# Will this change to a Trainium2 kernel pass its check?

The kernel runs 3 model parts in a row (bertb, ebf, cerebras) on the 8 cores of one Trainium2 chip. It is written with Tile and Bass and kept as a source tree under src/, which a build step joins into one file. The check builds it, runs it in the instruction-level simulator with the race detector on, and compares the outputs with a reference. The source before the change passes.

## The change

~~~diff
--- a/src/bertb/ffn.py
+++ b/src/bertb/ffn.py
@@ -1,14 +1,16 @@
 from src.bertb.config import BLOCKS, HIDDEN_BLOCKS, PART
-from src.common.linear import projecting
+from src.common.linear import products, projecting
 from src.common.norm import affine, normalize
 from src.common.world import Act, Alu
-def up(w, x1, vec, ring, hid):
-    w_up = w.stream["b.wup"]
-    def done(blocks, out):
+class Up:
+    def __init__(self, w, h, x1, vec, ring, hid):
+        self.w, self.h, self.vec, self.hid = w, h, vec, hid
+        w_up = w.stream["b.wup"]
+        pairs = lambda m: [(w_up[:, k, 128 * m:128 * (m + 1)], x1[:, h, k, :]) for k in range(BLOCKS)]
+        self.products = products(w, ring, HIDDEN_BLOCKS, PART, pairs)
+    def done(self, blocks, out):
         for i, m in enumerate(blocks):
-            w.nc.scalar.activation(hid[:, m, :, :].rearrange("p h t -> p (h t)"), out[:, i, :], Act.Gelu_apprx_tanh, bias=vec.col("b_up", m))
-    pairs = lambda m: [(w_up[:, k, 128 * m:128 * (m + 1)], x1[:, :, k, :]) for k in range(BLOCKS)]
-    yield from projecting(w, ring, HIDDEN_BLOCKS, 2 * PART, pairs, done)
+            self.w.nc.scalar.activation(self.hid[:, m, self.h, :], out[:, i, :], Act.Gelu_apprx_tanh, bias=self.vec.col("b_up", m))
 def down(w, h, hid, x1b, ring, z):
     w_down = w.stream["b.wdown"]
     def done(blocks, out):
--- a/src/bertb/plan.py
+++ b/src/bertb/plan.py
@@ -29,7 +29,7 @@
     Item("b.mixT", 1280, "b.att", "b.proj", 2),
     Item("b.recvab", 1280, "b.att", "b.proj"),
     Item("b.recvc", 1280, "b.att", "b.proj"),
-    Item("b.z", 960, "b.proj", "b.proj", 2),
+    Item("b.z", 960, "b.proj", "b.up", 2),
     Item("b.x1", 1920, "b.proj", "b.down"),
     Item("b.hid", 7680, "b.up", "b.down"),
     Item("b.x1b", 3840, "b.up", "b.down"),
@@ -37,6 +37,6 @@
     Item("b.y", 1920, "b.up", "c.in"),
     Item("b.all", 12288, "e.merge", "c.qkv", 2),
 ]
-for name, step in (("b10", "b.proj"), ("b11", "b.proj"), ("b20", "b.down"), ("b21", "b.down")):
-    ITEMS += norm_items(name, step, step, 6, 80)
+for h in range(2):
+    ITEMS += norm_items(f"b1{h}", "b.proj", "b.up", 6, 80) + norm_items(f"b2{h}", "b.down", "b.down", 6, 80)
 
--- a/src/bertb/tokens.py
+++ b/src/bertb/tokens.py
@@ -6,25 +6,37 @@
 def first(w, recv, own, vec):
     x1 = w.arena.tile("b.x1", [128, 2, BLOCKS, PART])
     z = [w.arena.tile("b.z", [128, BLOCKS, PART], copy=h) for h in range(2)]
-    products = [proj.proj(w, h, recv, own, vec, w.arena.ring(2 * h, 2 * h + 1), z[h]) for h in range(2)]
+    outputs = [proj.proj(w, h, recv, own, vec, w.arena.ring(2 * h, 2 * h + 1), z[h]) for h in range(2)]
     norms = [proj.norm(w, h, z[h], vec, w.arena.ring(4 + h, 6 + h), x1) for h in range(2)]
-    run(products[0])
-    next(products[1])
+    run(outputs[0])
+    next(outputs[1])
     next(norms[0])
-    run(products[1])
-    for h in (0, 1, 0, 1, 0, 1, 0, 1, 1):
-        w.warm(0.3, 3)
-        next(norms[h])
-    return x1
-def second(w, x1, vec, after):
+    run(outputs[1])
+    next(norms[0])
+    w.warm(0.6, 1)
+    next(norms[0])
+    next(norms[1])
+    w.warm(0.6, 1)
+    run(norms[0])
+    return x1, norms[1]
+def second(w, x1, rest, vec, after):
     hid = w.arena.tile("b.hid", [128, HIDDEN_BLOCKS, 2, PART])
     y = w.arena.tile("b.y", [128, 2, BLOCKS, PART])
     x1b = w.arena.tile("b.x1b", [128, 2, BLOCKS, PART], F32)
     z = [w.arena.tile("b.z2", [128, BLOCKS, PART], copy=h) for h in range(2)]
+    ups = [ffn.Up(w, h, x1, vec, w.arena.ring(0, 1, 2, 3), hid) for h in range(2)]
+    waiting = []
+    for product in ups[0].products:
+        waiting.append(product)
+        next(rest, None)
+    run(rest)
     w.table(GELU)
+    for product in waiting:
+        ups[0].done(*product)
     for k in range(BLOCKS):
         w.nc.vector.tensor_scalar(x1b[:, :, k, :], x1[:, :, k, :], vec.col("b_down", k), None, Alu.add)
-    run(ffn.up(w, x1, vec, w.arena.ring(0, 1, 2, 3), hid))
+    for product in ups[1].products:
+        ups[1].done(*product)
     w.table(EXP)
     run(ffn.down(w, 0, hid, x1b, w.arena.ring(4, 5), z[0]))
     norms = [chain(ffn.norm(w, h, z[h], vec, w.arena.ring(0, 1), y, warm=2 * h), after(h, y, 3 * h)) for h in range(2)]
--- a/src/common/linear.py
+++ b/src/common/linear.py
@@ -7,14 +7,17 @@
     for _ in projecting(w, ring, blocks, width, pairs, done):
         pass
 def projecting(w, ring, blocks, width, pairs, done, per=0):
+    for group, out in products(w, ring, blocks, width, pairs, per):
+        done(group, out)
+        yield
+def products(w, ring, blocks, width, pairs, per=0):
     per = per or 512 // width
     for first in range(0, blocks, per):
         group = range(first, min(first + per, blocks))
         out = ring.tile([128, len(group), width])
         for i, m in enumerate(group):
             chain(w.nc, out[:, i, :], pairs(m))
-        done(group, out)
-        yield
+        yield group, out
 def copy_out(w, out, in_):
     w.turn += 1
     if w.turn % 2:
--- a/src/ebf/gate.py
+++ b/src/ebf/gate.py
@@ -1,20 +1,38 @@
-from src.common.linear import chain, project
+from src.common.linear import chain
 from src.common.norm import affine, normalize
 from src.common.world import Act, Alu
 from src.ebf.config import BLOCKS, GATE_BLOCKS, NEAR, REACH, SEGMENTS, SPAN, TAPS, WIDE
 WIDTH = SEGMENTS * SPAN
 def near(ap):
     return ap.rearrange("p (s i) -> p s i", s=SEGMENTS)[:, :, REACH - 1:REACH - 1 + NEAR]
-def expand(w, hg, vec):
-    w_in = w.stream["e.win"]
-    halves = [w.arena.tile("e.both", [128, WIDE, WIDTH], copy=n) for n in range(2)]
-    def gelu(blocks, out):
-        for i, m in enumerate(blocks):
-            w.nc.scalar.activation(halves[m // WIDE][:, m % WIDE, :], out[:, i, :], Act.Gelu_apprx_tanh, bias=vec.col("b_in", m))
-    flat = lambda k: hg[:, k, :, :].rearrange("p s i -> p (s i)")
-    pairs = lambda m: [(w_in[:, k, 128 * m:128 * (m + 1)], flat(k)) for k in range(BLOCKS)]
-    project(w, w.arena.ring(0, 1, 2, 3), GATE_BLOCKS, WIDTH, pairs, gelu)
-    return halves
+EARLY = 4
+class Expand:
+    def __init__(self, w, hg, vec):
+        self.w, self.hg, self.vec = w, hg, vec
+        self.halves = [w.arena.tile("e.both", [128, WIDE, WIDTH], copy=n) for n in range(2)]
+        self.ring, self.early = w.arena.ring(*range(EARLY)), []
+    def product(self, out, m, part):
+        w_in = self.w.stream["e.win"]
+        chain(self.w.nc, part(out), [(w_in[:, k, 128 * m:128 * (m + 1)], part(self.hg[:, k, :, :])) for k in range(BLOCKS)])
+    def own(self):
+        inner = lambda ap: ap[:, :, REACH:SPAN - REACH]
+        for lo in range(0, 4 * EARLY, 4):
+            out = self.ring.tile([128, 4, SEGMENTS, SPAN])
+            self.early.append(out)
+            for i in range(4):
+                self.product(out[:, i, :, :], lo + i, inner)
+    def rest(self):
+        edges = lambda ap: ap.rearrange("p s (a b) -> p s a b", b=REACH)[:, :, 0:SPAN // REACH:SPAN // REACH - 1, :]
+        for lo in range(0, GATE_BLOCKS, 4):
+            early = lo // 4 < EARLY
+            out = self.early[lo // 4] if early else self.ring.tile([128, 4, SEGMENTS, SPAN])
+            for i in range(4):
+                self.product(out[:, i, :, :], lo + i, edges if early else lambda ap: ap)
+            for i in range(4):
+                m = lo + i
+                half = self.halves[m // WIDE][:, m % WIDE, :].rearrange("p (s i) -> p s i", s=SEGMENTS)
+                self.w.nc.scalar.activation(half, out[:, i, :, :], Act.Gelu_apprx_tanh, bias=self.vec.col("b_in", m))
+        return self.halves
 def contract(w, halves, diag, mask, vec, pair, ring):
     nc, w_out = w.nc, w.stream["e.wout"]
     keep, u = halves
--- a/src/ebf/hand_in.py
+++ b/src/ebf/hand_in.py
@@ -17,26 +17,28 @@
     w.nc.vector.tensor_copy(edge[:], groups[:, :, 0:8:7, :])
     edges = w.meeting.gather("e.edges", edge[:].rearrange("p g a b -> p (g a b)"))
     every = w.meeting.gather("e.every", mine[:].rearrange("p k t -> p (k t)"))
-    w.warm(4.5, 2)
     return edges, every
-def span(w, mine, edges, vec):
-    nc = w.nc
-    hg = w.arena.tile("e.hg", [128, BLOCKS, SEGMENTS, SPAN])
-    halo = w.arena.tile("e.halo", [128, GROUPS, 2, REACH])
-    groups = edges[:].rearrange("p r (g a b) -> p (r g) a b", a=2, b=REACH)
-    r = w.rank(nc.vector)
-    turn = 8 * GROUPS - 1
-    before = nc.s_assert_within((r * GROUPS + 7 * GROUPS - 1) % turn, 0, 7 * GROUPS)
-    after = nc.s_assert_within((r * GROUPS + GROUPS) % turn, 0, 7 * GROUPS)
-    for k in range(BLOCKS):
-        own = mine[:, k, :].rearrange("p (s i) -> p s i", s=SEGMENTS)
-        affine(w, hg[:, k, :, REACH:REACH + 32], own, vec.col("g_g", k), vec.col("b_g", k))
-    nc.vector.tensor_copy(halo[:, :, 0, :], groups[:, at(before, GROUPS), 1, :])
-    nc.vector.tensor_copy(halo[:, :, 1, :], groups[:, at(after, GROUPS), 0, :])
-    for k in range(BLOCKS):
-        out = hg[:, k, :, :].rearrange("p s (a b) -> p s a b", b=REACH)[:, :, 0:10:9, :]
-        affine(w, out, halo[:, SEGMENTS * k:SEGMENTS * (k + 1), :, :], vec.col("g_g", k), vec.col("b_g", k))
-    return hg
+class Span:
+    def __init__(self, w, vec):
+        self.w, self.vec = w, vec
+        self.tile = w.arena.tile("e.hg", [128, BLOCKS, SEGMENTS, SPAN])
+    def own(self, mine):
+        for k in range(BLOCKS):
+            own = mine[:, k, :].rearrange("p (s i) -> p s i", s=SEGMENTS)
+            affine(self.w, self.tile[:, k, :, REACH:REACH + 32], own, self.vec.col("g_g", k), self.vec.col("b_g", k))
+    def neighbours(self, edges):
+        nc = self.w.nc
+        halo = self.w.arena.tile("e.halo", [128, GROUPS, 2, REACH])
+        groups = edges[:].rearrange("p r (g a b) -> p (r g) a b", a=2, b=REACH)
+        r = self.w.rank(nc.vector)
+        turn = 8 * GROUPS - 1
+        before = nc.s_assert_within((r * GROUPS + 7 * GROUPS - 1) % turn, 0, 7 * GROUPS)
+        after = nc.s_assert_within((r * GROUPS + GROUPS) % turn, 0, 7 * GROUPS)
+        nc.vector.tensor_copy(halo[:, :, 0, :], groups[:, at(before, GROUPS), 1, :])
+        nc.vector.tensor_copy(halo[:, :, 1, :], groups[:, at(after, GROUPS), 0, :])
+        for k in range(BLOCKS):
+            out = self.tile[:, k, :, :].rearrange("p s (a b) -> p s a b", b=REACH)[:, :, 0:10:9, :]
+            affine(self.w, out, halo[:, SEGMENTS * k:SEGMENTS * (k + 1), :, :], self.vec.col("g_g", k), self.vec.col("b_g", k))
 def all_tokens(w, every, vec):
     ha = w.arena.tile("e.ha", [128, BLOCKS, PAD + TOKENS + PAD])
     w.nc.vector.memset(ha[:, :, 0:PAD + TOKENS + PAD:TOKENS + 1], 0.0)
--- a/src/ebf/load.py
+++ b/src/ebf/load.py
@@ -51,8 +51,8 @@
     def __init__(self, w, vec, name, key, taps):
         self.w, self.vec, self.key, self.taps = w, vec, key, taps
         self.tile = w.arena.tile(name, [128, taps * WIDE, 128])
-    def make(self, low, high):
+    def make(self, engine, low, high):
         for lo in range(low, high, 4):
             for n in (WIDE * j + b for j in range(self.taps) for b in range(lo, lo + 4)):
-                self.w.nc.gpsimd.tensor_scalar(self.tile[:, n, :], self.w.identity[:], self.vec.col(self.key, n), None, Alu.mult)
+                engine.tensor_scalar(self.tile[:, n, :], self.w.identity[:], self.vec.col(self.key, n), None, Alu.mult)
 
--- a/src/ebf/plan.py
+++ b/src/ebf/plan.py
@@ -28,9 +28,9 @@
     Item("e.ha", 9240, "e.in", "e.qkv"),
     Item("e.halo", 288, "e.in", "e.in"),
     Item("e.hg", 1440, "e.in", "e.in"),
-    Item("e.q", 816, "e.in", "e.att", 3),
-    Item("e.k", 1536, "e.in", "e.att", 3),
-    Item("e.v", 2304, "e.in", "e.att"),
+    Item("e.q", 816, "b.down", "e.att", 3),
+    Item("e.k", 1536, "b.down", "e.att", 3),
+    Item("e.v", 2304, "b.down", "e.att"),
     Item("e.s", 3072, "e.att", "e.att", 2),
     Item("e.p", 1536, "e.att", "e.att", 3),
     Item("e.pt", 1224, "e.att", "e.att", 2),
--- a/src/schedule.py
+++ b/src/schedule.py
@@ -77,19 +77,24 @@
     e_vec.turn(w.arena.ring(2))
     c_vec.turn(w.arena.ring(2))
     w.warm(4.2, 3)
-    x1 = b_tokens.first(w, recv, own, b_vec)
+    x1, rest = b_tokens.first(w, recv, own, b_vec)
     w.stream.advance("b.up")
     mine = e_hand_in.Mine(w)
     w.stream.advance("b.down")
-    y = b_tokens.second(w, x1, b_vec, mine.half)
+    y = b_tokens.second(w, x1, rest, b_vec, mine.half)
     edges, every = e_hand_in.start(w, mine.norm)
-    diag, diag3 = e_load.Diagonals(w, e_vec, "e.diag", "taps", TAPS), e_load.Diagonals(w, e_vec, "e.diag3", "merge_taps", MERGE_TAPS)
-    diag.make(0, WIDE)
-    diag3.make(0, 8)
+    span, diag = e_hand_in.Span(w, e_vec), e_load.Diagonals(w, e_vec, "e.diag", "taps", TAPS)
+    diag3 = e_load.Diagonals(w, e_vec, "e.diag3", "merge_taps", MERGE_TAPS)
+    span.own(mine.norm)
     heads = e_qkv.Heads(w)
+    diag.make(w.nc.vector, 0, 4)
+    diag.make(w.nc.gpsimd, 4, WIDE)
+    diag3.make(w.nc.gpsimd, 0, 8)
     w.table(GELU)
-    hg = e_hand_in.span(w, mine.norm, edges, e_vec)
-    halves = e_gate.expand(w, hg, e_vec)
+    expand = e_gate.Expand(w, span.tile, e_vec)
+    expand.own()
+    span.neighbours(edges)
+    halves = expand.rest()
     w.table(EXP)
     ha = e_hand_in.all_tokens(w, every, e_vec)
     w.stream.advance("e.qkv")
@@ -100,7 +105,7 @@
             next(filler)
     w.stream.advance("e.att")
     recv = e_attention.attention(w, heads, w.stream["e.bias"], e_vec, filler)
-    diag3.make(8, WIDE)
+    diag3.make(w.nc.gpsimd, 8, WIDE)
     run_rest(filler)
     w.warm(3, 0)
     xm = e_merge.residual(w, y, e_vec)
~~~

## Review

The change moves lifetimes in the plans of bertb and ebf, and the order of PSUM ring tiles. Which files exist in src/, so that the arena, ring and schedule code can be found?

~~~text
$ wc -l src/*
    1 src/NAME
   86 src/bertb/attention.py
    8 src/bertb/config.py
   23 src/bertb/ffn.py
   32 src/bertb/load.py
   16 src/bertb/out.py
   41 src/bertb/plan.py
   19 src/bertb/proj.py
   50 src/bertb/qkv.py
   34 src/bertb/tokens.py
  206 src/build.py
   18 src/cerebras/attention.py
   14 src/cerebras/config.py
   29 src/cerebras/ffn.py
   19 src/cerebras/hand_in.py
   20 src/cerebras/load.py
   14 src/cerebras/out.py
   45 src/cerebras/plan.py
   32 src/cerebras/proj.py
   25 src/cerebras/qkv.py
   76 src/common/arena.py
   64 src/common/attend.py
   17 src/common/consts.py
   43 src/common/exchange.py
   14 src/common/inboxes.py
   29 src/common/linear.py
   35 src/common/norm.py
   11 src/common/order.py
   10 src/common/rows.py
    7 src/common/steps.py
   54 src/common/stream.py
   42 src/common/vectors.py
   26 src/common/world.py
   19 src/ebf/attention.py
   16 src/ebf/config.py
   52 src/ebf/gate.py
   47 src/ebf/hand_in.py
   57 src/ebf/load.py
   27 src/ebf/merge.py
   23 src/ebf/mlp.py
   14 src/ebf/out.py
   58 src/ebf/plan.py
   17 src/ebf/proj.py
   41 src/ebf/qkv.py
   17 src/main.py
  128 src/schedule.py
 1676 total
~~~

The listing showed 45 Python files besides src/NAME, among them src/common/arena.py with 76 lines, which by its name likely places tiles. How does the arena turn the plan lifetimes into addresses, and what does ring() do with bank numbers?

~~~text
$ cat -n src/common/arena.py | sed -n '1,76p'
1	from dataclasses import dataclass
2	from random import Random
3	from src.common.steps import index
4	from src.common.world import BF16, F32
5	SBUF_BYTES = 206 * 1024
6	BANK = 2048
7	TRIES = 400
8	ALIGN = 64
9	@dataclass
10	class Item:
11	    name: str
12	    size: int
13	    first: str
14	    last: str
15	    copies: int = 1
16	    offset: int = -1
17	    def bytes(self):
18	        return -(-self.size // ALIGN) * ALIGN * self.copies
19	    def meets(self, other):
20	        return index(self.first) <= index(other.last) and index(other.first) <= index(self.last)
21	def layout(items):
22	    life = lambda i: index(i.last) - index(i.first) + 1
23	    orders = [lambda i, p=p: (-i.bytes() * life(i) ** p, index(i.first)) for p in (0, 0.25, 0.5, 0.75, 1, 1.5, 2)]
24	    orders += [lambda i, n=n: (i.bytes() < n, -life(i), -i.bytes()) for n in (2048, 4096, 8192, 16384)]
25	    orders += [lambda i, n=n: (i.bytes() < n, index(i.first), -i.bytes()) for n in (2048, 4096, 8192, 16384)]
26	    plans = [_first_fit(sorted(items, key=key)) for key in orders]
27	    dice = Random(1)
28	    for _ in range(TRIES):
29	        if min(plan[0] for plan in plans) <= SBUF_BYTES:
30	            break
31	        p = dice.random()
32	        shaken = {item.name: item.bytes() * life(item) ** p * (1 + dice.random()) for item in items}
33	        plans.append(_first_fit(sorted(items, key=lambda i: -shaken[i.name])))
34	    top, offsets = min(plans, key=lambda plan: plan[0])
35	    assert top <= SBUF_BYTES, f"the plan needs {top} bytes"
36	    for item in items:
37	        item.offset = offsets[item.name]
38	    return {item.name: item for item in items}
39	def _first_fit(items):
40	    placed, offsets, top = [], {}, 0
41	    for item in items:
42	        at = 0
43	        for other in sorted((o for o in placed if o.meets(item)), key=lambda o: offsets[o.name]):
44	            if at + item.bytes() <= offsets[other.name]:
45	                break
46	            at = max(at, offsets[other.name] + other.bytes())
47	        offsets[item.name] = at
48	        top = max(top, at + item.bytes())
49	        placed.append(item)
50	    return top, offsets
51	class Arena:
52	    def __init__(self, world, stack, items):
53	        self.items = layout(items)
54	        assert len(self.items) == len(items)
55	        self.pool = stack.enter_context(world.tc.sbuf_pool(name="arena", bufs=1))
56	        self.banks = stack.enter_context(world.tc.psum_pool(name="banks", bufs=1))
57	        self.made = 0
58	    def tile(self, name, shape, dtype=BF16, copy=0):
59	        item = self.items[name]
60	        size = 4 if dtype == F32 else 2
61	        for n in shape[1:]:
62	            size *= n
63	        assert size <= item.size and copy < item.copies, (name, size, item.size)
64	        self.made += 1
65	        step = -(-item.size // ALIGN) * ALIGN
66	        return self.pool.tile(shape, dtype, offset=item.offset + copy * step, name=f"{name.replace('.', '_')}_{self.made}")
67	    def ring(self, *starts):
68	        return Ring(self, starts)
69	class Ring:
70	    def __init__(self, arena, starts):
71	        self.arena, self.starts, self.turn = arena, starts, 0
72	    def tile(self, shape, dtype=F32):
73	        start = self.starts[self.turn % len(self.starts)]
74	        self.turn += 1
75	        self.arena.made += 1
76	        return self.arena.banks.tile(shape, dtype, offset=start * BANK, name=f"bank{start}_{self.arena.made}")
~~~

Lines 17 to 48 of arena.py place items by inclusive step ranges, and lines 58 to 76 pass explicit offsets for SBUF tiles and PSUM banks. How do the steps follow one another, so that the lifetimes can be compared?

~~~text
$ cat -n src/common/steps.py | sed -n '1,7p'
1	STEPS = (
2	    "b.in", "b.qkv", "b.att", "b.proj", "b.up", "b.down",
3	    "e.in", "e.qkv", "e.att", "e.gate", "e.proj", "e.merge", "e.mlp",
4	    "c.in", "c.qkv", "c.att", "c.proj", "c.up", "c.down",
5	)
6	def index(step):
7	    return STEPS.index(step)
~~~

steps.py lists 19 steps in order. In tokens.py of the diff, x1 and both z tiles are made in first, and norms use rings 4 + h and 6 + h. Which tiles does proj.norm make, how many yields does it have, and on which engines does it run?

~~~text
$ cat -n src/bertb/proj.py | sed -n '1,19p'
1	from src.bertb.config import BLOCKS, PART
2	from src.common.linear import projecting
3	from src.common.norm import affine, normalize
4	from src.common.world import Alu
5	def proj(w, h, recv, own, vec, ring, z):
6	    w_ab, w_c = w.stream["b.woab"], w.stream["b.woc"]
7	    def done(blocks, out):
8	        rows = slice(blocks[0], blocks[-1] + 1)
9	        ins = w.nc.vector.tensor_tensor(z[:, rows, :], out[:], own[:, h, rows, :], Alu.add)
10	        w.stream.hold(ins)
11	    def pairs(m):
12	        c = slice(128 * m, 128 * (m + 1))
13	        return [(w_ab[:, g, c], recv[0][:, 2 * g + h, :]) for g in range(4)] + [(w_c[:, g, c], recv[1][:, 2 * g + h, :]) for g in range(4)]
14	    yield from projecting(w, ring, BLOCKS, PART, pairs, done, per=3)
15	def norm(w, h, z, vec, ring, x1):
16	    yield from normalize(w, f"b1{h}", ring, z[:], z[:])
17	    for k in range(BLOCKS):
18	        affine(w, x1[:, h, k, :], z[:, k, :], vec.col("g_a", k), vec.col("b_a", k), act=k % 3 == 2)
19	    yield
~~~

proj.py line 16 runs normalize, imported from norm.py. Which tiles and yields does normalize have in norm.py?

~~~text
$ cat -n src/common/norm.py | sed -n '1,35p'
1	from src.common.arena import Item
2	from src.common.linear import chain
3	from src.common.world import Act, Alu, BF16, F32
4	def items(name, first, last, blocks, width):
5	    return [Item(name + ".sq", 2 * blocks * width, first, last), Item(name + ".log", 4 * width, first, last), Item(name + ".rstd", 2 * width, first, last)]
6	def normalize(w, name, ring, z, c, out=None, form=lambda ap: ap, warm=0):
7	    nc = w.nc
8	    blocks, width = z.shape[1], z.shape[2]
9	    size = 128.0 * blocks
10	    ones = w.ones[:]
11	    sums = ring.tile([128, width])
12	    chain(nc, sums[:], [(ones, z[:, k, :]) for k in range(blocks)])
13	    wide = lambda ap: ap[:, None, :].broadcast_to([128, blocks, width])
14	    nc.vector.scalar_tensor_tensor(c, wide(sums[:]), -1.0 / size, z, Alu.mult, Alu.add)
15	    yield
16	    squares = w.arena.tile(name + ".sq", [128, blocks, width])
17	    nc.vector.tensor_tensor(squares[:], c, c, Alu.mult)
18	    if warm:
19	        w.warm(1.2, warm)
20	    yield
21	    spread = ring.tile([128, width])
22	    chain(nc, spread[:], [(ones, squares[:, k, :]) for k in range(blocks)])
23	    log = w.arena.tile(name + ".log", [128, width], F32)
24	    rstd = w.arena.tile(name + ".rstd", [128, width])
25	    nc.scalar.activation(log[:], spread[:], Act.Ln, bias=w.eps[:], scale=1.0 / size)
26	    nc.scalar.activation(rstd[:], log[:], Act.Exp, scale=-0.5)
27	    if warm:
28	        w.warm(1.2, warm)
29	    yield
30	    nc.vector.tensor_tensor(c if out is None else out, form(c), form(wide(rstd[:])), Alu.mult)
31	    yield
32	def affine(w, out, n, gain, bias, act=False):
33	    if act:
34	        return w.nc.scalar.activation(out, n, Act.Identity, bias=bias, scale=gain)
35	    return w.nc.vector.tensor_scalar(out, n, gain, bias, Alu.mult, Alu.add)
~~~

proj.py and norm.py showed five yields in a norm, with b1 squares, log and rstd made at lines 16, 23 and 24, so norms[1] keeps four yields for second. When does Stream allocate a weight tile relative to its step?

~~~text
$ cat -n src/common/stream.py | sed -n '1,54p'
1	from dataclasses import dataclass
2	from src.common.arena import Item
3	from src.common.order import after
4	from src.common.world import BF16
5	RING = 6
6	PIECE_BYTES = 1 << 19
7	@dataclass
8	class Load:
9	    name: str
10	    key: str
11	    height: int
12	    columns: int
13	    first: str
14	    last: str
15	    rows: int = 128
16	    group: int = 0
17	    low: int = 0
18	    part: str = ""
19	    @property
20	    def when(self):
21	        return self.first + self.part
22	    def blocks(self):
23	        return self.height // (self.group or self.rows)
24	    def item(self):
25	        return Item(self.name, self.blocks() * self.columns * 2, self.first, self.last)
26	class Stream:
27	    def __init__(self, w, loads):
28	        self.w, self.waiting, self.tiles = w, list(loads), {}
29	        self.sems = [w.tc.alloc_semaphore(f"stream_{i}") for i in range(RING)]
30	        self.turn, self.held = 0, None
31	    def hold(self, ins):
32	        self.held = ins.ins
33	    def __getitem__(self, name):
34	        return self.tiles[name]
35	    def advance(self, step):
36	        for load in [x for x in self.waiting if x.when == step]:
37	            self.waiting.remove(load)
38	            self._issue(load)
39	    def _issue(self, load):
40	        blocks = load.blocks()
41	        t = self.w.arena.tile(load.name, [load.rows, blocks, load.columns], BF16)
42	        source = self.w.ins[load.key].rearrange("(k p) n -> p k n", k=blocks)[load.low:load.low + load.rows, :, :]
43	        per = max(1, min(blocks, PIECE_BYTES // (load.rows * load.columns * 2)))
44	        pieces = [slice(lo, min(lo + per, blocks)) for lo in range(0, blocks, per)]
45	        self.put(load.name, t, [(t[:, piece, :], source[:, piece, :]) for piece in pieces])
46	    def put(self, name, tile, copies, sources=()):
47	        sem = self.sems[self.turn % RING]
48	        self.turn += 1
49	        with self.w.tc.tile_critical(name="load_" + name.replace(".", "_"), done={(sem, 16 * len(copies)): [tile, *sources]}) as section:
50	            for out, in_ in copies:
51	                self.w.nc.sync.dma_start(out=out, in_=in_).then_inc(sem, 16)
52	        if self.held is not None:
53	            after(self.w.tc, section, self.held)
54	        self.tiles[name] = tile
~~~

stream.py lines 35 to 45 showed that advance allocates each load's tile at the moment the step is named, and b.down is named before second in schedule.py line 83. Which loads and items of bertb start at b.down, and what lifetimes do they have?

~~~text
$ cat -n src/bertb/plan.py | sed -n '1,41p'
1	from src.common.arena import Item
2	from src.common.norm import items as norm_items
3	from src.common.stream import Load
4	LOADS = [
5	    Load("b.wk", "bertb_w_k", 768, 192, "b.in", "b.qkv"),
6	    Load("b.wq", "bertb_w_q", 768, 192, "b.in", "b.qkv"),
7	    Load("b.wv", "bertb_w_v", 768, 192, "b.in", "b.qkv"),
8	    Load("b.woab", "bertb_w_o", 768, 768, "b.qkv", "b.proj", rows=128, group=192),
9	    Load("b.woc", "bertb_w_o", 768, 768, "b.qkv", "b.proj", rows=64, group=192, low=128),
10	    Load("b.wup", "bertb_w_up", 768, 3072, "b.qkv", "b.up"),
11	    Load("b.wdown", "bertb_w_down", 3072, 768, "b.qkv", "b.down"),
12	]
13	ITEMS = [load.item() for load in LOADS] + [
14	    Item("bh.rows", 256, "b.in", "b.in", 2),
15	    Item("bh.vec", 64, "b.in", "b.att"),
16	    Item("b.rows", 256, "b.in", "b.qkv", 2),
17	    Item("b.vec", 512, "b.in", "e.in"),
18	    Item("b.xn", 15360, "b.in", "b.in"),
19	    Item("b.xT", 15360, "b.in", "b.qkv"),
20	    Item("b.own", 3840, "b.qkv", "b.proj"),
21	    Item("b.q", 1280, "b.in", "b.att", 3),
22	    Item("b.k", 2560, "b.in", "b.att", 3),
23	    Item("b.v", 3900, "b.in", "b.att"),
24	    Item("b.low", 12, "b.qkv", "b.att", 4),
25	    Item("b.top", 10, "b.qkv", "b.att", 3),
26	    Item("b.pt", 1280, "b.att", "b.att", 3),
27	    Item("b.recip", 20, "b.att", "b.att", 2),
28	    Item("b.mix", 1920, "b.att", "b.att"),
29	    Item("b.mixT", 1280, "b.att", "b.proj", 2),
30	    Item("b.recvab", 1280, "b.att", "b.proj"),
31	    Item("b.recvc", 1280, "b.att", "b.proj"),
32	    Item("b.z", 960, "b.proj", "b.proj", 2),
33	    Item("b.x1", 1920, "b.proj", "b.down"),
34	    Item("b.hid", 7680, "b.up", "b.down"),
35	    Item("b.x1b", 3840, "b.up", "b.down"),
36	    Item("b.z2", 960, "b.up", "b.down", 2),
37	    Item("b.y", 1920, "b.up", "c.in"),
38	    Item("b.all", 12288, "e.merge", "c.qkv", 2),
39	]
40	for name, step in (("b10", "b.proj"), ("b11", "b.proj"), ("b20", "b.down"), ("b21", "b.down")):
41	    ITEMS += norm_items(name, step, step, 6, 80)
~~~

The bertb plan showed its loads and items with their first and last steps. Which loads and items of ebf start at b.down, b.up or e.in?

~~~text
$ cat -n src/ebf/plan.py | sed -n '1,58p'
1	from src.common.arena import Item
2	from src.common.norm import items as norm_items
3	from src.common.stream import Load
4	LOADS = [
5	    Load("e.wk", "ebf_w_k", 768, 192, "b.qkv", "e.qkv", part=" 2"),
6	    Load("e.wq", "ebf_w_q", 768, 192, "b.qkv", "e.qkv", part=" 2"),
7	    Load("e.wv", "ebf_w_v", 768, 192, "b.qkv", "e.qkv", part=" 2"),
8	    Load("e.win", "ebf_w_in", 768, 3072, "b.qkv", "e.in", part=" 2"),
9	    Load("e.wo", "ebf_w_o", 768, 768, "b.up", "e.proj", rows=96),
10	    Load("e.wout", "ebf_w_out", 1536, 768, "b.up", "e.gate"),
11	    Load("e.wmerge", "ebf_w_merge", 1536, 768, "b.down", "e.merge"),
12	    Load("e.wmup", "ebf_w_mup", 768, 1536, "e.qkv", "e.mlp"),
13	    Load("e.wmdown", "ebf_w_mdown", 1536, 768, "e.qkv", "e.mlp"),
14	]
15	ITEMS = [load.item() for load in LOADS] + [
16	    Item("e.rows", 256, "b.in", "b.proj", 2),
17	    Item("e.vec", 1024, "b.in", "e.mlp"),
18	    Item("e.rawbias", 3074, "b.in", "b.in"),
19	    Item("e.mask", 240, "b.in", "e.proj"),
20	    Item("e.diag", 21504, "e.in", "e.gate"),
21	    Item("e.diag3", 9216, "e.in", "e.merge"),
22	    Item("e.bias", 18432, "b.qkv", "e.att"),
23	    Item("e.mine", 1152, "b.down", "e.in"),
24	    Item("e.c", 576, "b.down", "e.in", 2),
25	    Item("e.edge", 288, "e.in", "e.in"),
26	    Item("e.edges", 2304, "b.att", "e.in"),
27	    Item("e.every", 9216, "b.att", "e.in"),
28	    Item("e.ha", 9240, "e.in", "e.qkv"),
29	    Item("e.halo", 288, "e.in", "e.in"),
30	    Item("e.hg", 1440, "e.in", "e.in"),
31	    Item("e.q", 816, "e.in", "e.att", 3),
32	    Item("e.k", 1536, "e.in", "e.att", 3),
33	    Item("e.v", 2304, "e.in", "e.att"),
34	    Item("e.s", 3072, "e.att", "e.att", 2),
35	    Item("e.p", 1536, "e.att", "e.att", 3),
36	    Item("e.pt", 1224, "e.att", "e.att", 2),
37	    Item("e.stat", 16, "e.att", "e.att", 5),
38	    Item("e.mix", 384, "e.att", "e.att", 2),
39	    Item("e.mixT", 1632, "e.att", "e.proj"),
40	    Item("e.recv", 1632, "b.att", "e.proj"),
41	    Item("e.both", 2880, "e.in", "e.gate", 2),
42	    Item("e.prod", 2448, "e.qkv", "e.gate"),
43	    Item("e.pair", 2448, "e.qkv", "e.merge"),
44	    Item("e.merged", 2304, "e.merge", "e.merge"),
45	    Item("e.xm", 2304, "e.gate", "e.merge"),
46	    Item("e.x2", 1152, "e.merge", "e.mlp"),
47	    Item("e.h2", 1152, "e.mlp", "e.mlp"),
48	    Item("e.hid", 2304, "e.mlp", "e.mlp"),
49	    Item("e.y", 1152, "e.mlp", "c.proj"),
50	    Item("e.all", 12288, "c.in", "c.att"),
51	]
52	for norm in (
53	    ("e10", "b.down", "e.in", 6, 48),
54	    ("e11", "b.down", "e.in", 6, 48),
55	    ("e2", "e.qkv", "e.gate", 12, 120),
56	    ("e3", "e.mlp", "e.mlp", 6, 96),
57	):
58	    ITEMS += norm_items(*norm)
~~~

The plans showed e.wmerge, 18432 bytes, as a load that starts at b.down, and b.wup, b.z and the b1 items end at b.up under the change. The hazards are e.wmerge over those bytes, rings 0 to 3, and two-part accumulation in e banks. Which docs lines describe explicit offsets, release and manual schedules?

~~~text
$ grep -rnE 'offset=|releas|manual_schedule|evict' docs
(library or docs, not printed)
~~~

The hits pointed to docs/trainium-docs/programming-models/02-tile.md, lines 29 to 65 on offsets and 184 on manual schedules. When does the first write of an overlapping tile wait?

~~~text
$ cat -n docs/trainium-docs/programming-models/02-tile.md | sed -n '46,66p'
(library or docs, not printed)
~~~

02-tile.md line 48 showed that the first write of a tile placed with offset= waits for the last use of tiles written earlier on its bytes. So b11.sq, b11.log and b11.rstd written after e.wmerge on common bytes would likely wait for e.merge. The two-part accumulation in e banks is another hazard. What do chain, project and projecting of linear.py do with the start flag of each matmul?

~~~text
$ cat -n src/common/linear.py | sed -n '1,29p'
1	from src.common.world import Act, Alu
2	def chain(nc, out, pairs):
3	    last = len(pairs) - 1
4	    for i, (lhs, rhs) in enumerate(pairs):
5	        nc.tensor.matmul(out, lhs, rhs, start=i == 0, stop=i == last)
6	def project(w, ring, blocks, width, pairs, done):
7	    for _ in projecting(w, ring, blocks, width, pairs, done):
8	        pass
9	def projecting(w, ring, blocks, width, pairs, done, per=0):
10	    per = per or 512 // width
11	    for first in range(0, blocks, per):
12	        group = range(first, min(first + per, blocks))
13	        out = ring.tile([128, len(group), width])
14	        for i, m in enumerate(group):
15	            chain(w.nc, out[:, i, :], pairs(m))
16	        done(group, out)
17	        yield
18	def copy_out(w, out, in_):
19	    w.turn += 1
20	    if w.turn % 2:
21	        w.nc.vector.tensor_copy(out, in_)
22	    else:
23	        w.nc.scalar.activation(out, in_, Act.Identity)
24	def add_out(w, out, in_, bias, scale=1.0):
25	    w.turn += 1
26	    if w.turn % 2 or scale != 1.0:
27	        w.nc.vector.tensor_scalar(out, in_, bias, scale, Alu.add, Alu.mult)
28	    else:
29	        w.nc.scalar.activation(out, in_, Act.Identity, bias=bias)
~~~

linear.py left chain as the change uses it, with start at the first k only. The new own and edges parts fill one PSUM bank by several start and stop groups. What do docs say about start, banks and accumulation groups?

~~~text
$ grep -rnE 'start=True|zero region|accumulation group|pending' docs
(library or docs, not printed)
~~~

02-psum.md line 105 showed that start clears bits over a zone of PSUM, not data. The layout decides whether e.wmerge lies on b11.sq, b11.log or b11.rstd, and the 210944-byte limit is line 5 of arena.py. The address of e.wmerge against b11.sq, b11.log and b11.rstd stays open.

## Verdict

1. The change carries norms[1] from first into second, after advance("b.down") has issued e.wmerge (schedule.py 83, stream.py 35-45), splits the matmuls of the first 16 gate blocks into inner and edge columns, and lengthens b.z, b1 and e.q, e.k, e.v lifetimes.
2. Norm steps: norm.py 15-31 and proj.py 19 give five yields; norms[0] finishes in first, norms[1] finishes in second before ups[1] reads x1. Rings 5 and 7 serve norms[1], 0 to 3 serve ups.
3. PSUM: 24 blocks in groups of six likely fill four banks, freed by ups[0].done before ups[1] is written. Gate: four early banks, then banks 0 and 1 again after their activations. Start clears bits, not data (02-psum.md 105), and each group closes before the next, so inner values survive.
4. The heaviest risk: e.wmerge starts at b.down, the b1 items now end at b.up, so arena.py 19-48 may overlap them. b11.sq, b11.log and b11.rstd are first written after e.wmerge; an overlap would make the writing engine (DVE for sq, ACT for log and rstd) wait for e.merge (02-tile.md 48), likely a deadlock. Hand placement of several orders put e.wmerge inside the bytes of b.wup, apart from b11, but the chosen plan, and its fit in 210944 bytes, was not settled. This stays open and is weighed as likely safe.

Forecast: passes.

## The check

~~~text
tile_stack_bertb_ebf_cerebras.py: 44 modules, 1557 lines
Relative error of output 0 in the simulator: 5.341e-03
Relative error of output 1 in the simulator: 7.259e-03
Relative error of output 2 in the simulator: 7.893e-03
1 passed
~~~

## What the pass rests on

The kernel passed with three relative errors below 0.008. Another load-bearing choice is that Expand holds EARLY unfinished tiles. In the changed gate.py, how many ring banks back those tiles, and in which order do own and rest write them?

~~~text
$ cat -n src/ebf/gate.py | sed -n '1,36p'
1	from src.common.linear import chain
2	from src.common.norm import affine, normalize
3	from src.common.world import Act, Alu
4	from src.ebf.config import BLOCKS, GATE_BLOCKS, NEAR, REACH, SEGMENTS, SPAN, TAPS, WIDE
5	WIDTH = SEGMENTS * SPAN
6	def near(ap):
7	    return ap.rearrange("p (s i) -> p s i", s=SEGMENTS)[:, :, REACH - 1:REACH - 1 + NEAR]
8	EARLY = 4
9	class Expand:
10	    def __init__(self, w, hg, vec):
11	        self.w, self.hg, self.vec = w, hg, vec
12	        self.halves = [w.arena.tile("e.both", [128, WIDE, WIDTH], copy=n) for n in range(2)]
13	        self.ring, self.early = w.arena.ring(*range(EARLY)), []
14	    def product(self, out, m, part):
15	        w_in = self.w.stream["e.win"]
16	        chain(self.w.nc, part(out), [(w_in[:, k, 128 * m:128 * (m + 1)], part(self.hg[:, k, :, :])) for k in range(BLOCKS)])
17	    def own(self):
18	        inner = lambda ap: ap[:, :, REACH:SPAN - REACH]
19	        for lo in range(0, 4 * EARLY, 4):
20	            out = self.ring.tile([128, 4, SEGMENTS, SPAN])
21	            self.early.append(out)
22	            for i in range(4):
23	                self.product(out[:, i, :, :], lo + i, inner)
24	    def rest(self):
25	        edges = lambda ap: ap.rearrange("p s (a b) -> p s a b", b=REACH)[:, :, 0:SPAN // REACH:SPAN // REACH - 1, :]
26	        for lo in range(0, GATE_BLOCKS, 4):
27	            early = lo // 4 < EARLY
28	            out = self.early[lo // 4] if early else self.ring.tile([128, 4, SEGMENTS, SPAN])
29	            for i in range(4):
30	                self.product(out[:, i, :, :], lo + i, edges if early else lambda ap: ap)
31	            for i in range(4):
32	                m = lo + i
33	                half = self.halves[m // WIDE][:, m % WIDE, :].rearrange("p (s i) -> p s i", s=SEGMENTS)
34	                self.w.nc.scalar.activation(half, out[:, i, :, :], Act.Gelu_apprx_tanh, bias=self.vec.col("b_in", m))
35	        return self.halves
36	def contract(w, halves, diag, mask, vec, pair, ring):
~~~

gate.py line 13 gives the ring EARLY banks, 0 to 3, and lines 19 to 23 make and write four tiles in own before rest adds their edges from line 26. PE keeps written order. Does one bank fewer, with the same four unfinished tiles, stop the build?

The ring of Expand has as many PSUM banks as own has unfinished tiles, four. With three banks, the fourth tile of own falls on bank 0, where the first early tile lies. Its first matmul must wait for the last use of that tile, which is the edge matmuls and the Gelu activation in rest. Those edge matmuls stand later in the same PE order, which manual_schedule fixes, so PE would wait for itself and Tile's scheduler should refuse the kernel as deadlocked.

~~~diff
--- a/src/ebf/gate.py
+++ b/src/ebf/gate.py
@@ -10,7 +10,7 @@
     def __init__(self, w, hg, vec):
         self.w, self.hg, self.vec = w, hg, vec
         self.halves = [w.arena.tile("e.both", [128, WIDE, WIDTH], copy=n) for n in range(2)]
-        self.ring, self.early = w.arena.ring(*range(EARLY)), []
+        self.ring, self.early = w.arena.ring(*range(EARLY - 1)), []
     def product(self, out, m, part):
         w_in = self.w.stream["e.win"]
         chain(self.w.nc, part(out), [(w_in[:, k, 128 * m:128 * (m + 1)], part(self.hg[:, k, :, :])) for k in range(BLOCKS)])
~~~

A deadlock at the build is likely: Tile's scheduler should report a matmul on the fourth early tile, in bank 0, waiting for the release of the first early tile, whose edge matmuls come later on PE.

~~~text
tile_stack_bertb_ebf_cerebras.py: 44 modules, 1557 lines
E   concourse.bass_interp.DeadlockException: Deadlock detected!
E   Tile e_wmup_315_2599 (needed by I-5515, InstRemoteWaitInc from src/common/stream.py:49) is waiting for a slot of tag 'offset=0 bytes=18432 bufs=1 align_bytes=32' of pool 'arena' (bufs=1); live tiles on the bytes of that tag's free slots: e_win_48_393.
E   Tile e_wmdown_316_2609 (needed by I-5520, InstRemoteWaitInc from src/common/stream.py:49) is waiting for a slot of tag 'offset=18432 bytes=18432 bufs=1 align_bytes=32' of pool 'arena' (bufs=1); live tiles on the bytes of that tag's free slots: e_win_48_393.
E   Tile bank0_310_2356 (needed by I-2357, InstMatmult from src/common/linear.py:5) is waiting for a slot of tag 'offset=0 bytes=2048 bufs=1 align_bytes=32' of pool 'banks' (bufs=1); all of that tag's slots are held by bank0_307_2281.
E   Tile c_wk_317_2619 (needed by I-5525, InstRemoteWaitInc from src/common/stream.py:49) is waiting for a slot of tag 'offset=76800 bytes=9216 bufs=1 align_bytes=32' of pool 'arena' (bufs=1); live tiles on the bytes of that tag's free slots: e_hg_295_2148.
E   If the tiles on a line above must be live at the same time, raise bufs= for their tag or give some of them another tag.
E   If tiles on the same bytes must be live at the same time, give one of them other bytes, for example with offset= or a larger ring window.
Core 0 deadlocked waiting for tile slot e_wmup_315_2599 (space=SB, bytes=2359296, tag=Some("offset=0 bytes=18432 bufs=1 align_bytes=32_arena_95")) in I-5515
Core 0 deadlocked waiting for tile slot e_wmdown_316_2609 (space=SB, bytes=2359296, tag=Some("offset=18432 bytes=18432 bufs=1 align_bytes=32_arena_95")) in I-5520
Core 0 deadlocked waiting for tile slot bank0_310_2356 (space=PSUM, bytes=262144, tag=Some("offset=0 bytes=2048 bufs=1 align_bytes=32_banks_98")) in I-2357
Core 0 deadlocked waiting for tile slot c_wk_317_2619 (space=SB, bytes=1179648, tag=Some("offset=76800 bytes=9216 bufs=1 align_bytes=32_arena_95")) in I-5525
(cores stuck: [0]; every core's waits and its program are in check.log)
1 failed
~~~

## Why

In src/ebf/gate.py, Expand.own leaves four PSUM tiles unfinished until Expand.rest adds their edge matmuls and Gelu reads them; with a ring of four banks the kernel passed. By 02-tile.md line 48, the first write to a tile placed with offset= is held until every tile previously written on those bytes has been used for the last time. With three banks and nothing else changed, Tile's scheduler refused the build: bank0_310_2356, needed by a matmul, waited for the slot held by bank0_307_2281, whose edge matmuls were written later. The runs do not isolate the rest of the change, such as the place of e.wmerge. In the gate's expand step, the versions that passed wrote each tile's last matmul and Gelu read before its bank was taken again, while the failing version took bank 0 again with edge matmuls still to be written.

Read before the verdict: src/common/arena.py:1-76, src/common/steps.py:1-7, src/bertb/proj.py:1-19, src/common/norm.py:1-35, src/common/stream.py:1-54, src/bertb/plan.py:1-41, src/ebf/plan.py:1-58, docs/trainium-docs/programming-models/02-tile.md:46-66, src/common/linear.py:1-29.
